# Will this change to a Trainium2 kernel pass its check?

The kernel runs 3 model parts in a row (beit, dsv2, gptneo) on the 8 cores of one Trainium2 chip. It is written with Tile and Bass and kept as a source tree under src/, which a build step joins into one file. The check builds it, runs it in the instruction-level simulator with the race detector on, and compares the outputs with a reference. The source before the change passes.

## The change

~~~diff
--- a/src/dsv2/attention.py
+++ b/src/dsv2/attention.py
@@ -1,9 +1,7 @@
 from concourse import mybir
 from src.common.consts import first_column
-from src.common.pe import accumulate, empty
 from src.common.softmax import attend
 ALU = mybir.AluOpType
-MIX = (5, 6, 5)
 def scale_residual(nc, c, t, s):
     g = first_column("dsv2_g_m")
     for m in range(2):
@@ -12,21 +10,23 @@
 def run(nc, arena, c, t, s, at):
     def scores(tiles):
         n = tiles[0]
-        i, h = n // 2, n % 2
+        h, i = n // 3, n % 3
         q, out = slice(i * 128, (i + 1) * 128), arena.bank(n % 3, 128 * (i + 1))
         nc.tensor.matmul(out, t.qn[:, h, q], t.kn[:, h, 0:128 * (i + 1)], start=True, stop=False)
         nc.tensor.matmul(out[:, q], c.eye[:], c.mask[:], start=False, stop=False)
         nc.tensor.matmul(out, t.qr[:, h, q], t.lat[:, 2:4 + 2 * i, 4, :], start=False, stop=True).then_inc(s.pe, 1)
-    def mix(i):
-        for h in range(2):
-            mm = accumulate(nc, arena.bank(MIX[i])[:, h * 128:(h + 1) * 128],
-                            ((t.v[:, r, h * 128:(h + 1) * 128], t.pt[:, h, r, i * 128:(i + 1) * 128]) for r in range(i + 1)))
+    def mix(h):
+        out = arena.bank(5 + h, 384)
+        for r in range(3):
+            mm = nc.tensor.matmul(out[:, r * 128:384], t.v[:, r, h * 128:(h + 1) * 128], t.pt[:, h, r, r * 128:384],
+                                  start=r == 0, stop=r == 2)
         mm.then_inc(s.pe, 1)
-    def leave(i):
-        empty(nc, s, True, (t.mixs0, t.mixs1, t.mixs2)[i][:], arena.bank(MIX[i], 256).rearrange("p (h c) -> p h c", h=2))
+    def leave(h):
+        nc.scalar.copy((t.mixs0, t.mixs1)[h][:], arena.bank(5 + h, 384)).then_inc(s.act, 1)
     nc.tensor.wait_ge(s.act, at[1])
     nc.tensor.wait_ge(s.dve, at[2])
-    return attend(nc, arena, c, s, at, [128, 128, 256, 256, 384, 384], (0, 1, 2), 1, scores, t.p, t.small[:, 4:28], (4, 7),
-                  lambda n: t.pt[:, n % 2, 0:n // 2 + 1, n // 2 * 128:n // 2 * 128 + 128], (1, 4),
-                  {0: (2, (0, 1)), 1: (4, (2, 3)), 2: (6, (4, 5))}, mix, leave)
+    (pe, act, dve, pool), left = attend(
+        nc, arena, c, s, at, [128, 256, 384] * 2, (0, 1, 2), 1, scores, t.p, t.small[:, 4:28], (4, 7),
+        lambda n: t.pt[:, n // 3, 0:n % 3 + 1, n % 3 * 128:n % 3 * 128 + 128], (1, 4), {0: (3, (1, 2)), 1: (6, (4, 5))}, mix, leave)
+    return (pe, act, dve, pool), left[0]
 
--- a/src/dsv2/out_proj.py
+++ b/src/dsv2/out_proj.py
@@ -8,11 +8,12 @@
     ss = arena.bank(2, 384)
     load = NUMBER["dsv2.wo"]
     nc.tensor.wait_ge(s.ring[load % RING], 16 * (load // RING + 1))
-    for m in range(2):
-        for kt in range(16):
-            mm = nc.tensor.matmul(arena.bank(m, 384), t.wo[:, kt, m * 128:(m + 1) * 128], t.mixall[:, kt // 2, kt % 2, :],
-                                  start=kt == 0, stop=kt == 15)
-            if kt == 15 or (m, kt) == (0, 3):
+    for h, mix in enumerate((t.mix0, t.mix1)):
+        for m in range(2):
+            for r in range(8):
+                mm = nc.tensor.matmul(arena.bank(m, 384), t.wo[:, 2 * r + h, m * 128:(m + 1) * 128], mix[:, r, :],
+                                      start=h == 0 and r == 0, stop=h == 1 and r == 7)
+            if h or m == 0:
                 mm.then_inc(s.pe, 1)
     for m, xgs in enumerate((t.xgs0, t.xgs1)):
         y = arena.bank(m, 384)
--- a/src/dsv2/plan.py
+++ b/src/dsv2/plan.py
@@ -21,7 +21,8 @@
     "dsv2.hT0": ("early", 0, [128, 8, 4, 64], BF16),
     "dsv2.hT1": ("early", 4096, [128, 8, 4, 64], BF16),
     "dsv2.lat": ("early", 8192, [128, 8, 5, 64], BF16),
-    "dsv2.mixall": ("early", 13312, [128, 8, 2, 384], BF16),
+    "dsv2.mix0": ("early", 13312, [128, 8, 384], BF16),
+    "dsv2.mix1": ("early", 19456, [128, 8, 384], BF16),
     "dsv2.resid": ("early", 25600, [128, 8, 2, 64], BF16),
     "dsv2.qn": ("early", 27648, [128, 2, 384], BF16),
     "dsv2.qr": ("early", 29184, [128, 2, 384], BF16),
@@ -30,9 +31,8 @@
     "dsv2.pt": ("early", 33792, [128, 2, 3, 384], BF16),
     "dsv2.p": ("early", 38400, [128, 3, 384], BF16),
     "dsv2.latv": ("act", 2048, [128, 4, 384], BF16),
-    "dsv2.mixs0": ("act", 5120, [128, 2, 128], BF16),
-    "dsv2.mixs1": ("act", 5632, [128, 2, 128], BF16),
-    "dsv2.mixs2": ("act", 6144, [128, 2, 128], BF16),
+    "dsv2.mixs0": ("act", 5120, [128, 384], BF16),
+    "dsv2.mixs1": ("act", 5888, [128, 384], BF16),
     "dsv2.x2T": ("raw", 24576, [128, 2, 384], F32),
     "dsv2.residg": ("act", 6656, [128, 2, 384], BF16),
     "dsv2.xgs0": ("act", 8448, [128, 384], BF16),
--- a/src/dsv2/stages.py
+++ b/src/dsv2/stages.py
@@ -8,8 +8,8 @@
 from src.gptneo import stages as gptneo
 def attention(k):
     nc, tc, arena, c, s, t, b = k.nc, k.tc, k.arena, k.c, k.s, k.d, k.b
-    land = [t.hT0, t.hT1, t.resid, t.lat, t.mixall]
-    with tc.collective(replica_groups=EVERY, shared_outs=[x[:] for x in land], sems=7) as cc:
+    land = [t.hT0, t.hT1, t.resid, t.lat, t.mix0, t.mix1]
+    with tc.collective(replica_groups=EVERY, shared_outs=[x[:] for x in land], sems=6) as cc:
         for n, (dst, src) in enumerate(((t.hT0, b.h00), (t.hT1, b.h01))):
             gather(cc, n, beit.flat(dst), src[:].rearrange("p k c -> p (k c)"))
         scatter(cc, 2, beit.flat(t.resid), b.y0T[:].rearrange("p d (s k) c -> p (d s) (k c)", k=2))
@@ -31,12 +31,12 @@
         with tc.tile_critical(name="dsv2_mix", done=done):
             warm(nc, arena, c, 0, 10)
             at = lift.run(nc, arena, c, t, s)
-            at, left = mix.run(nc, arena, c, t, s, at)
-            done.update({(s.act, left[i]): [x[:]] for i, x in enumerate((t.mixs0, t.mixs1, t.mixs2))})
-            settle(done, s, at, [t.lat, t.latv, t.lift, t.kn, t.v, t.qn, t.qr, t.p, t.pt, t.small, t.resid, t.residg,
+            at, first = mix.run(nc, arena, c, t, s, at)
+            done[(s.act, first)] = [t.mixs0[:]]
+            settle(done, s, at, [t.lat, t.latv, t.lift, t.kn, t.v, t.qn, t.qr, t.p, t.pt, t.small, t.mixs1, t.resid, t.residg,
                                  c.eye, c.ones, c.mask, c.cols_b, *arena.banks])
-        for i, src in enumerate((t.mixs0, t.mixs1, t.mixs2)):
-            gather(cc, 4 + i, t.mixall[:, :, :, i * 128:(i + 1) * 128], src[:], "R p h c -> S p R h c")
+        for h, (dst, src) in enumerate(((t.mix0, t.mixs0), (t.mix1, t.mixs1))):
+            gather(cc, 4 + h, dst[:], src[:])
         beit.rows(k)
 def experts(k):
     nc, tc, arena, c, s, t = k.nc, k.tc, k.arena, k.c, k.s, k.d
@@ -48,7 +48,7 @@
             warm(nc, arena, c, 3, 3)
             at = out_proj.run(nc, arena, c, t, s)
             done.update({(s.dve, 1): [t.xgs0[:]], (s.dve, 4): [t.xgs1[:]], (s.dve, 5): [t.x2T[:]]})
-            settle(done, s, at, [t.wo, t.mixall, t.resid, t.residg, t.x2T, t.sq, t.ssrow, c.ones, c.eye, c.cols_b,
+            settle(done, s, at, [t.wo, t.mix0, t.mix1, t.resid, t.residg, t.x2T, t.sq, t.ssrow, c.ones, c.eye, c.cols_b,
                                  *[arena.banks[i] for i in (0, 1, 2, 3)]])
         gather(cc, 0, t.xg0[:], t.xgs0[:])
         gather(cc, 1, t.xg1[:], t.xgs1[:])
~~~

## Review

The change regroups the dsv2 attention mix by head instead of by query block and calls the shared softmax helper with new tables. How does attend in src/common/softmax.py use the widths, banks, groups, mix and leave arguments, and which semaphore counts does it wait for?

~~~text
$ cat -n src/common/softmax.py | sed -n '1,80p'
1	from concourse import mybir
2	from src.common.pe import turn
3	from src.common.warm import warm
4	ALU = mybir.AluOpType
5	ACT = mybir.ActivationFunctionType
6	AX = mybir.AxisListType
7	def attend(nc, arena, c, s, at, widths, ring, group, scores, p, m, turned, dst, on_act, after, mix, leave, idle=None, fill=None):
8	    pe, act, dve, pool = at
9	    count, ahead = len(widths), len(ring) // group
10	    of_scores, of_exp, evac, left, due = {}, {}, {}, {}, []
11	    def form(g):
12	        tiles = range(g * group, min((g + 1) * group, count))
13	        scores(tiles)
14	        for i, n in enumerate(tiles):
15	            of_scores[n] = pe + i + 1
16	        return len(tiles)
17	    for g in range(ahead):
18	        pe += form(g)
19	    for n in range(-1, count + 1):
20	        if n + 1 < count:
21	            sb, pn, k = arena.bank(ring[(n + 1) % len(ring)], widths[n + 1]), p[:, (n + 1) % 3, 0:widths[n + 1]], 4 * n + 4
22	            nc.vector.wait_ge(s.pe, of_scores[n + 1])
23	            nc.vector.tensor_reduce(m[:, k:k + 1], sb, AX.X, ALU.max, negate=True).then_inc(s.dve, 1)
24	            dve += 1
25	            nc.scalar.wait_ge(s.dve, dve)
26	            nc.scalar.activation(pn, sb, ACT.Exp, bias=m[:, k:k + 1], scale=1.0, accum_out=m[:, k + 1:k + 2]).then_inc(s.act, 1)
27	            act += 1
28	            of_exp[n + 1] = act
29	        if 0 <= n < count:
30	            pn, k, w = p[:, n % 3, 0:widths[n]], 4 * n, widths[n]
31	            nc.vector.wait_ge(s.act, of_exp[n])
32	            nc.vector.reciprocal(m[:, k + 2:k + 3], m[:, k + 1:k + 2]).then_inc(s.dve, 1)
33	            nc.vector.wait_ge(s.dve, dve + 1)
34	            nc.vector.tensor_scalar(pn, pn, m[:, k + 2:k + 3], None, ALU.mult).then_inc(s.dve, 1)
35	            dve += 2
36	            nc.tensor.wait_ge(s.dve, dve)
37	            if n >= 2:
38	                nc.tensor.wait_ge(*evac[n - 2])
39	            tp = arena.bank16(turned[n % 2])
40	            turn(nc, tp, (pn[:, r * 128:(r + 1) * 128] for r in range(w // 128)), c.eye).then_inc(s.pe, 1)
41	            pe += 1
42	            of_turn = pe
43	            if (n + 1) % group == 0 and n + 1 + (ahead - 1) * group < count:
44	                pe += form((n + 1) // group + ahead - 1)
45	            if fill is not None:
46	                pe, act = fill(n, pe, act)
47	            if idle is not None:
48	                warm(nc, arena, c, idle, 1)
49	        for h, ready in due:
50	            nc.scalar.wait_ge(s.pe, ready)
51	            leave(h)
52	            act += 1
53	            left[h] = act
54	        due = []
55	        if n >= 1:
56	            w = widths[n - 1]
57	            src = arena.bank16(turned[(n - 1) % 2])[:, 0:w].rearrange("p (r t) -> p r t", t=128)
58	            if n - 1 in on_act:
59	                nc.scalar.wait_ge(s.pe, before_turn)
60	                nc.scalar.copy(dst(n - 1), src).then_inc(s.act, 1)
61	                act += 1
62	                evac[n - 1] = (s.act, act)
63	            else:
64	                nc.vector.wait_ge(s.pe, before_turn)
65	                nc.vector.tensor_copy(dst(n - 1), src).then_inc(s.dve, 1)
66	                dve += 1
67	                evac[n - 1] = (s.dve, dve)
68	        if n >= 0:
69	            before_turn = of_turn
70	        for h, (last, tiles) in after.items():
71	            if n == last:
72	                for i in tiles:
73	                    nc.tensor.wait_ge(*evac[i])
74	                mix(h)
75	                pe += 1
76	                due.append((h, pe))
77	    for h, ready in due:
78	        nc.scalar.wait_ge(s.pe, ready)
79	        leave(h)
80	        act += 1
~~~

Lines 70 to 76 of src/common/softmax.py make the tensor engine wait only for the listed evacuations before mix, and lines 77 to 80 drain the last group without setting left inside the lines read. What does attend return after line 80, and is left filled for group 0?

~~~text
$ cat -n src/common/softmax.py | sed -n '76,110p'
76	                due.append((h, pe))
77	    for h, ready in due:
78	        nc.scalar.wait_ge(s.pe, ready)
79	        leave(h)
80	        act += 1
81	        left[h] = act
82	    return (pe, act, dve, pool), left
~~~

Line 82 returns the counts and left, and line 53 fills left for group 0 in the loop. The change moves the tile list, the semaphore count of the collective and the done table in src/dsv2/stages.py. What surrounds these lines now, and how are gather, settle and done used there?

~~~text
$ cat -n src/dsv2/stages.py | sed -n '1,80p'
1	from contextlib import contextmanager
2	from src.beit import stages as beit
3	from src.common.exchange import EVERY, credit, gather, hold, scatter
4	from src.common.sems import settle
5	from src.common.warm import warm
6	from src.dsv2 import attention as mix
7	from src.dsv2 import config, down as out_sums, experts as hidden, finish as total, latents, lift, out_proj, query, weights
8	from src.gptneo import stages as gptneo
9	def attention(k):
10	    nc, tc, arena, c, s, t, b = k.nc, k.tc, k.arena, k.c, k.s, k.d, k.b
11	    land = [t.hT0, t.hT1, t.resid, t.lat, t.mixall]
12	    with tc.collective(replica_groups=EVERY, shared_outs=[x[:] for x in land], sems=7) as cc:
13	        for n, (dst, src) in enumerate(((t.hT0, b.h00), (t.hT1, b.h01))):
14	            gather(cc, n, beit.flat(dst), src[:].rearrange("p k c -> p (k c)"))
15	        scatter(cc, 2, beit.flat(t.resid), b.y0T[:].rearrange("p d (s k) c -> p (d s) (k c)", k=2))
16	        done = {}
17	        with tc.tile_critical(name="dsv2_entry", done=done):
18	            nc.sync.wait_ge(s.pe, 2)
19	            k.load(done, "dsv2.wu0", "dsv2.wg1")
20	            warm(nc, arena, c, 6, 4)
21	            at = latents.norm(nc, arena, c, t, s)
22	            at = latents.turn(nc, arena, c, t, s, at)
23	            done[(s.dve, at[2])] = [t.lsrc[:]]
24	            warm(nc, arena, c, 6, 7)
25	            query.first_half(nc, arena, t)
26	            at = query.second_half(nc, arena, t, s, at)
27	            settle(done, s, at, [t.wqc, t.latn, t.ktmp, t.krot, t.kcs, t.small, t.hT0, t.hT1, t.qn, t.qr, t.qtab,
28	                                 c.eye, c.ones, c.cols_b, c.eps6, *arena.banks])
29	        gather(cc, 3, beit.flat(t.lat), t.lsrc[:].rearrange("p k c -> p (k c)"))
30	        done = {}
31	        with tc.tile_critical(name="dsv2_mix", done=done):
32	            warm(nc, arena, c, 0, 10)
33	            at = lift.run(nc, arena, c, t, s)
34	            at, left = mix.run(nc, arena, c, t, s, at)
35	            done.update({(s.act, left[i]): [x[:]] for i, x in enumerate((t.mixs0, t.mixs1, t.mixs2))})
36	            settle(done, s, at, [t.lat, t.latv, t.lift, t.kn, t.v, t.qn, t.qr, t.p, t.pt, t.small, t.resid, t.residg,
37	                                 c.eye, c.ones, c.mask, c.cols_b, *arena.banks])
38	        for i, src in enumerate((t.mixs0, t.mixs1, t.mixs2)):
39	            gather(cc, 4 + i, t.mixall[:, :, :, i * 128:(i + 1) * 128], src[:], "R p h c -> S p R h c")
40	        beit.rows(k)
41	def experts(k):
42	    nc, tc, arena, c, s, t = k.nc, k.tc, k.arena, k.c, k.s, k.d
43	    with tc.collective(replica_groups=EVERY, shared_outs=[x[:] for x in (t.xg0, t.xg1, t.ssall, t.x2all)], sems=4) as cc:
44	        done = {}
45	        with tc.tile_critical(name="dsv2_out", done=done):
46	            nc.sync.wait_ge(s.pe, 1)
47	            k.load(done, "gptneo.k0", "gptneo.k1")
48	            warm(nc, arena, c, 3, 3)
49	            at = out_proj.run(nc, arena, c, t, s)
50	            done.update({(s.dve, 1): [t.xgs0[:]], (s.dve, 4): [t.xgs1[:]], (s.dve, 5): [t.x2T[:]]})
51	            settle(done, s, at, [t.wo, t.mixall, t.resid, t.residg, t.x2T, t.sq, t.ssrow, c.ones, c.eye, c.cols_b,
52	                                 *[arena.banks[i] for i in (0, 1, 2, 3)]])
53	        gather(cc, 0, t.xg0[:], t.xgs0[:])
54	        gather(cc, 1, t.xg1[:], t.xgs1[:])
55	        gather(cc, 2, t.ssall[:], t.ssrow[:], "R p c -> S (R p) c")
56	        gather(cc, 3, t.x2all[:], t.x2T[:, :, 368:384], "R p m c -> S p R m c")
57	    done = {}
58	    with tc.tile_critical(name="dsv2_x2rows", done=done):
59	        at = total.residual_rows(nc, arena, c, t, s)
60	        settle(done, s, at, [t.x2T, t.x2n, c.eye32, arena.banks[5], arena.banks[6]])
61	    gptneo.keys(k, 0)
62	    gptneo.keys(k, 1)
63	    done = {}
64	    with tc.tile_critical(name="dsv2_up", done=done):
65	        nc.sync.wait_ge(s.pe, 1)
66	        k.load(done, "dsv2.wu1", "gptneo.wo")
67	        warm(nc, arena, c, 7, 3)
68	        at = hidden.up(nc, arena, c, t, s)
69	        settle(done, s, at, [t.xg0, t.xg1, t.wg, t.wu, t.ssall, t.rst, t.rstg, t.gates, t.t1, t.t2, t.sil, t.hid, c.ones, c.eye, c.ones32,
70	                             c.eps6, *[arena.banks[i] for i in (0, 1, 2, 3, 4, 7)]])
71	@contextmanager
72	def sums(k):
73	    t, g = k.d, k.g
74	    land = [t.yall0, t.yall1, t.y16all, t.y1all0, t.y1all1, t.y1all2, g.mixall, g.oall]
75	    with k.tc.collective(replica_groups=EVERY, shared_outs=[x[:] for x in land] + [k.rows0[:, :]], sems=11) as cc:
76	        yield cc
77	def last_tokens(k, cc):
78	    nc, arena, s, t = k.nc, k.arena, k.s, k.d
79	    done = {}
80	    with k.tc.tile_critical(name="dsv2_last", done=done):
~~~

The change reorders the output projection in src/dsv2/out_proj.py and moves an early increment of the tensor engine's semaphore. What does each wait in this file protect?

~~~text
$ cat -n src/dsv2/out_proj.py | sed -n '1,60p'
1	from concourse import mybir
2	from src.common.consts import first_column
3	from src.common.order import NUMBER
4	from src.common.sems import RING
5	ALU = mybir.AluOpType
6	def run(nc, arena, c, t, s):
7	    g = first_column("dsv2_g_m")
8	    ss = arena.bank(2, 384)
9	    load = NUMBER["dsv2.wo"]
10	    nc.tensor.wait_ge(s.ring[load % RING], 16 * (load // RING + 1))
11	    for m in range(2):
12	        for kt in range(16):
13	            mm = nc.tensor.matmul(arena.bank(m, 384), t.wo[:, kt, m * 128:(m + 1) * 128], t.mixall[:, kt // 2, kt % 2, :],
14	                                  start=kt == 0, stop=kt == 15)
15	            if kt == 15 or (m, kt) == (0, 3):
16	                mm.then_inc(s.pe, 1)
17	    for m, xgs in enumerate((t.xgs0, t.xgs1)):
18	        y = arena.bank(m, 384)
19	        nc.vector.wait_ge(s.pe, m + 2)
20	        nc.vector.scalar_tensor_tensor(xgs[:], y, c.cols_b[:, g + m:g + m + 1], t.residg[:, m, :], ALU.mult, ALU.add).then_inc(s.dve, 1)
21	        nc.vector.tensor_tensor(t.x2T[:, m, :].rearrange("p (r c) -> p r c", r=6), y.rearrange("p (r c) -> p r c", r=6),
22	                                t.resid[:, 2:8, m, :], ALU.add).then_inc(s.dve, 1)
23	        nc.vector.wait_ge(s.dve, 3 * m + 2)
24	        nc.vector.tensor_tensor(t.sq[:, m, :], t.x2T[:, m, :], t.x2T[:, m, :], ALU.mult).then_inc(s.dve, 1)
25	    for m in range(2):
26	        nc.tensor.wait_ge(s.dve, 3 * m + 3)
27	        nc.tensor.matmul(ss, c.ones[:], t.sq[:, m, :], start=m == 0, stop=m == 1).then_inc(s.pe, 1)
28	    nc.scalar.wait_ge(s.pe, 5)
29	    nc.scalar.copy(t.ssrow[:], ss[0:1, :]).then_inc(s.act, 1)
30	    return 5, 1, 6, 0
~~~

In src/dsv2/out_proj.py line 19 waits for counts m + 2. The change places dsv2.mix0, mix1, mixs0 and mixs1 in the zones early and act of src/dsv2/plan.py. Which tiles lie beside them, and do any bytes overlap with the new sizes?

~~~text
$ cat -n src/dsv2/plan.py | sed -n '1,70p'
1	from src.common.arena import BF16, F32
2	TABLE = {
3	    "dsv2.wqr": ("raw", 0, [128, 16, 384], BF16),
4	    "dsv2.wkvr": ("raw", 12288, [128, 16, 576], BF16),
5	    "dsv2.wqc": ("attn", 0, [128, 8, 512], BF16),
6	    "dsv2.lift": ("attn", 17408, [128, 4, 512], BF16),
7	    "dsv2.wo": ("attn", 21504, [128, 16, 256], BF16),
8	    "dsv2.wg": ("gate", 0, [128, 16, 880], BF16),
9	    "dsv2.wu": ("up", 0, [128, 16, 880], BF16),
10	    "dsv2.wd": ("down", 0, [128, 7, 2048], BF16),
11	    "dsv2.diag": ("act", 2048, [128, 16, 128], BF16),
12	    "dsv2.qtab": ("const", 3200, [128, 384], F32),
13	    "dsv2.cs": ("const", 4736, [128, 3, 128], BF16),
14	    "dsv2.kcs": ("const", 5504, [64, 128], BF16),
15	    "dsv2.gates": ("const", 5760, [128, 2, 384], BF16),
16	    "dsv2.lsrc": ("const", 7296, [128, 5, 64], BF16),
17	    "dsv2.latn": ("const", 7936, [64, 512], BF16),
18	    "dsv2.krot": ("const", 8960, [64, 2, 64], BF16),
19	    "dsv2.ktmp": ("const", 9216, [64, 2, 64], F32),
20	    "dsv2.small": ("const", 9728, [128, 64], F32),
21	    "dsv2.hT0": ("early", 0, [128, 8, 4, 64], BF16),
22	    "dsv2.hT1": ("early", 4096, [128, 8, 4, 64], BF16),
23	    "dsv2.lat": ("early", 8192, [128, 8, 5, 64], BF16),
24	    "dsv2.mixall": ("early", 13312, [128, 8, 2, 384], BF16),
25	    "dsv2.resid": ("early", 25600, [128, 8, 2, 64], BF16),
26	    "dsv2.qn": ("early", 27648, [128, 2, 384], BF16),
27	    "dsv2.qr": ("early", 29184, [128, 2, 384], BF16),
28	    "dsv2.kn": ("early", 30720, [128, 2, 384], BF16),
29	    "dsv2.v": ("early", 32256, [128, 3, 256], BF16),
30	    "dsv2.pt": ("early", 33792, [128, 2, 3, 384], BF16),
31	    "dsv2.p": ("early", 38400, [128, 3, 384], BF16),
32	    "dsv2.latv": ("act", 2048, [128, 4, 384], BF16),
33	    "dsv2.mixs0": ("act", 5120, [128, 2, 128], BF16),
34	    "dsv2.mixs1": ("act", 5632, [128, 2, 128], BF16),
35	    "dsv2.mixs2": ("act", 6144, [128, 2, 128], BF16),
36	    "dsv2.x2T": ("raw", 24576, [128, 2, 384], F32),
37	    "dsv2.residg": ("act", 6656, [128, 2, 384], BF16),
38	    "dsv2.xgs0": ("act", 8448, [128, 384], BF16),
39	    "dsv2.xgs1": ("act", 9216, [128, 384], BF16),
40	    "dsv2.sq": ("act", 9984, [128, 2, 384], BF16),
41	    "dsv2.ssrow": ("act", 11520, [1, 384], F32),
42	    "dsv2.x2n": ("act", 5376, [128, 3, 256], F32),
43	    "dsv2.xg0": ("early", 0, [128, 8, 384], BF16),
44	    "dsv2.xg1": ("early", 6144, [128, 8, 384], BF16),
45	    "dsv2.x2all": ("early", 12288, [128, 8, 2, 16], F32),
46	    "dsv2.ssall": ("early", 40960, [8, 384], F32),
47	    "dsv2.rst": ("early", 27648, [128, 384], F32),
48	    "dsv2.rstg": ("early", 29184, [128, 2, 384], F32),
49	    "dsv2.t1": ("early", 32256, [128, 2, 384], F32),
50	    "dsv2.t2": ("early", 35328, [128, 2, 384], F32),
51	    "dsv2.sil": ("early", 38400, [128, 2, 384], BF16),
52	    "dsv2.hid": ("act", 0, [128, 7, 384], BF16),
53	    "dsv2.ysrc0": ("early", 13312, [128, 2048], BF16),
54	    "dsv2.ysrc1": ("early", 17408, [128, 2048], BF16),
55	    "dsv2.ysrc2": ("early", 21504, [128, 2048], BF16),
56	    "dsv2.yall0": ("gate", 0, [128, 8, 256], BF16),
57	    "dsv2.yall1": ("gate", 4096, [128, 8, 256], BF16),
58	    "dsv2.y16all": ("gate", 12288, [128, 8, 256], BF16),
59	    "dsv2.y1all0": ("up", 0, [128, 8, 256], BF16),
60	    "dsv2.y1all1": ("up", 4096, [128, 8, 256], BF16),
61	    "dsv2.y1all2": ("up", 8192, [128, 8, 256], BF16),
62	    "dsv2.four": ("up", 12288, [128, 4, 256], F32),
63	    "dsv2.y16r": ("gate", 20992, [128, 512], BF16),
64	    "dsv2.y16s": ("gate", 22016, [128, 16, 16], BF16),
65	    "dsv2.y1n0": ("gate", 25088, [128, 256], BF16),
66	    "dsv2.y1n1": ("gate", 25600, [128, 256], BF16),
67	    "dsv2.y1n2": ("gate", 26112, [128, 256], BF16),
68	}
~~~

The plan puts mix0 at early 13312 and mix1 at 19456, each 8*384*2 = 6144 bytes, ending at 25600 where resid begins, and mixs1 ends at act 6656 where residg begins. The change moves mixs1 from an own entry of done into the list of settle in src/dsv2/stages.py. How does settle in src/common/sems.py fill done, and which counts does each tile get?

~~~text
$ cat -n src/common/sems.py | sed -n '1,60p'
1	RING = 24
2	class Sems:
3	    def __init__(self, tc):
4	        self.pe, self.act, self.dve, self.pool, self.sp = (tc.alloc_semaphore(n) for n in ("pe", "act", "dve", "pool", "sp"))
5	        self.rows = tc.alloc_semaphore("rows")
6	        self.first = tc.alloc_semaphore("first")
7	        self.cols_a, self.cols_b = tc.alloc_semaphore("cols_a"), tc.alloc_semaphore("cols_b")
8	        self.ring = [tc.alloc_semaphore(f"ring{i}") for i in range(RING)]
9	def settle(done, s, at, tensors):
10	    for sem, value in zip((s.pe, s.act, s.dve, s.pool), at):
11	        if value:
12	            done.setdefault((sem, value), []).extend(x[:] for x in tensors)
~~~

settle extends done under final counts. The tensor engine is to write banks 5 and 6 in mix, after src/dsv2/lift.py in the same critical. Which banks does lift fill, which engine reads them, and what counts does it return for the waits on s.act and s.dve before attend in attention.py?

~~~text
$ cat -n src/dsv2/lift.py | sed -n '1,60p'
1	from src.common.order import NUMBER
2	from src.common.pe import accumulate, empty
3	from src.common.sems import RING
4	from src.dsv2.attention import scale_residual
5	def run(nc, arena, c, t, s):
6	    scale_residual(nc, c, t, s)
7	    nc.vector.tensor_copy(t.latv[:].rearrange("p k (r c) -> p k r c", r=6),
8	                          t.lat[:, 2:8, 0:4, :].rearrange("p r k c -> p k r c")).then_inc(s.dve, 1)
9	    load = NUMBER["dsv2.lift"]
10	    nc.tensor.wait_ge(s.ring[load % RING], 16 * (load // RING + 1))
11	    for h in range(2):
12	        out = arena.bank(3 + h, 384)
13	        accumulate(nc, out, ((t.lift[:, k, h * 256:h * 256 + 128], t.lat[:, 2:8, k, :]) for k in range(4))).then_inc(s.pe, 1)
14	        nc.scalar.wait_ge(s.pe, h + 1)
15	        empty(nc, s, True, t.kn[:, h, :], out)
16	    nc.tensor.wait_ge(s.dve, 1)
17	    for j in range(3):
18	        out = arena.bank((5, 6, 3)[j], 256)
19	        if j == 2:
20	            nc.tensor.wait_ge(s.act, 1)
21	        v = t.lift[:].rearrange("p k (h c) -> p k h c", h=2)[:, :, :, 128:256]
22	        accumulate(nc, out, ((t.latv[:, k, j * 128:(j + 1) * 128], v[:, k, :, :]) for k in range(4))).then_inc(s.pe, 1)
23	        nc.vector.wait_ge(s.pe, 3 + j)
24	        empty(nc, s, False, t.v[:, j, :], out)
25	    return 5, 2, 4, 0
~~~

In lift.py banks 5 and 6 are read by the vector engine at s.dve counts 2 and 3 (count 4 is its read of bank 3), and line 25 returns 5, 2, 4, 0, so the wait on s.dve before attend in attention.py covers them. Open hazards: shared bytes of mix0, mix1 and mixs1, and partial stop in banks 5 and 6. In attention.py the new mix would issue its last matmul with stop over columns 256 to 384 only, while start covers all 384 columns. Which files of the docs define what start and stop mean for PSUM?

~~~text
$ grep -rnE '\bstop\b.*(accum|psum|group|flag|bool)|accumulation group|zero region|zero_region|pending' docs
(library or docs, not printed)
~~~

The grep pointed to docs/trainium-docs/memories/02-psum.md lines 113 and 169: on hardware no effect of stop was observed, and the simulator's group check, which skip_group_check=True turns off for a matmul, allows one open group per bank and quadrant, closed by stop. What exactly makes the simulator object, in particular to a read of columns that the closing matmul did not write?

~~~text
$ cat -n docs/trainium-docs/memories/02-psum.md | sed -n '154,190p'
(library or docs, not printed)
~~~

The page says that, for matmuls without skip_group_check=True, the simulator allows one open group per bank and quadrant, closed by stop, and objects to a read of data of a still-open group; whether a closing matmul of 128 columns closes all 384 is not shown. Does any matmul in src already close a group with a stop over fewer columns than its start?

~~~text
$ grep -rnE stop= src
src/gptneo/norm.py:23:    nc.tensor.matmul(total, c.ones32[:], t.sums[:, 0, :], start=True, stop=True).then_inc(s.pe, 1)
src/gptneo/norm.py:36:    nc.tensor.matmul(var, c.ones32[:], t.sums[:, 2, :], start=True, stop=True).then_inc(s.pe, 1)
src/gptneo/attention.py:12:        mm = nc.tensor.matmul(sT[:, n:n + 1], t.kp[:, n // 16, n % 16, :], t.qb[:, n:n + 1], start=True, stop=True)
src/gptneo/attention.py:14:    nc.tensor.matmul(new, t.prod[:], c.ones32[:, 0:1], start=True, stop=True).then_inc(s.pe, 1)
src/gptneo/attention.py:50:    nc.tensor.matmul(share, c.ones32[0:32, :], t.diag[:], start=True, stop=True).then_inc(s.pe, 1)
src/gptneo/attention.py:53:        mm = nc.tensor.matmul(out[:, n:n + 1], t.vp[:, n // 16, n % 16, :], t.pT[:, n:n + 1], start=True, stop=True)
src/gptneo/out_proj.py:14:        mm = nc.tensor.matmul(out, t.mixall[:, k // 2, (k % 2) * 16:(k % 2) * 16 + 16], t.wo[:, k, :], start=k == 0, stop=k == 15)
src/gptneo/out_proj.py:16:            nc.tensor.matmul(out[:, m * 128:(m + 1) * 128], t.xr[:, m, :], c.eye[:], start=False, stop=False)
src/common/warm.py:3:        nc.tensor.matmul(arena.bank(bank), c.ones[:], c.eye[:].unsqueeze(1).broadcast_to([128, 4, 128]), start=True, stop=True)
src/common/pe.py:4:        mm = nc.tensor.matmul(out, w, x, start=i == 0, stop=i == len(terms) - 1)
src/beit/mlp.py:14:            mm = nc.tensor.matmul(arena.bank(UP[m]), t.wup[:, k, m * 128:(m + 1) * 128], t.hall0[:, :, i, :], start=i == 0, stop=False)
src/beit/mlp.py:19:            mm = nc.tensor.matmul(arena.bank(UP[m]), t.wup[:, k, m * 128:(m + 1) * 128], t.hall1[:, :, i, :], start=False, stop=i == 3)
src/beit/mlp.py:36:            mm = nc.tensor.matmul(out, t.wdn[:, k, f * 128:(f + 1) * 128], t.hid[:, k, :], start=k == 0, stop=k == 3)
src/beit/finish.py:27:        row = nc.tensor.matmul(arena.bank(6, 64), c.ones[:], t.sq[:, k, :], start=k == 0, stop=k == 7)
src/beit/finish.py:28:        col = nc.tensor.matmul(arena.bank(7, 1, rows=64), t.sq[:, k, :], c.ones[:, 0:1], start=k == 0, stop=k == 7)
src/beit/attention.py:17:            nc.tensor.matmul(arena.bank(SCORES[n % 4]), c.flip[:], t.hank[:, n % 2, lo:lo + 512], start=True, stop=False)
src/beit/attention.py:20:            nc.tensor.matmul(arena.bank(SCORES[n % 4]), t.qT[own[n % 2], q], t.kT[own[n % 2], :], start=False, stop=True).then_inc(s.pe, 1)
src/beit/attention.py:24:                mm = nc.tensor.matmul(arena.banks[4][own[h], :], t.v[:, r, own[h]], t.pt[:, h, r, :], start=r == 0, stop=r == 3)
src/beit/out_proj.py:24:                                  start=k == 0, stop=k == 7)
src/beit/out_proj.py:41:    nc.tensor.matmul(both, c.halves[:], t.aggr[:, 0, :], start=True, stop=True).then_inc(s.pe, 1)
src/beit/qkv.py:20:            mm = nc.tensor.matmul(arena.bank(bank), w[:, k, :], t.hT[:, k, :], start=k == 0, stop=k == 7)
src/dsv2/down.py:12:                                  start=kk == 0, stop=kk == 6)
src/dsv2/experts.py:17:    nc.tensor.matmul(ss, c.ones32[0:8, :], t.ssall[:], start=True, stop=True).then_inc(s.pe, 1)
src/dsv2/query.py:8:            nc.tensor.matmul(arena.bank(bank, 384), t.wqc[:, k, n * 128:(n + 1) * 128], t.hT0[:, 2:8, k, :], start=k == 0, stop=False)
src/dsv2/query.py:14:            mm = nc.tensor.matmul(out, t.wqc[:, 4 + k, n * 128:(n + 1) * 128], t.hT1[:, 2:8, k, :], start=False, stop=k == 3)
src/dsv2/latents.py:18:                                      start=k == 0 and half == 0, stop=k == 7 and half == 1)
src/dsv2/attention.py:17:        nc.tensor.matmul(out, t.qn[:, h, q], t.kn[:, h, 0:128 * (i + 1)], start=True, stop=False)
src/dsv2/attention.py:18:        nc.tensor.matmul(out[:, q], c.eye[:], c.mask[:], start=False, stop=False)
src/dsv2/attention.py:19:        nc.tensor.matmul(out, t.qr[:, h, q], t.lat[:, 2:4 + 2 * i, 4, :], start=False, stop=True).then_inc(s.pe, 1)
src/dsv2/weights.py:23:        nc.tensor.matmul(out, t.diag[:, k, :], t.wqr[:, k, :], start=True, stop=False)
src/dsv2/weights.py:24:        nc.tensor.matmul(out, t.diag[:, 8 + k, :], t.wqr[:, 8 + k, :], start=False, stop=True).then_inc(s.pe, 1)
src/dsv2/out_proj.py:14:                                  start=kt == 0, stop=kt == 15)
src/dsv2/out_proj.py:27:        nc.tensor.matmul(ss, c.ones[:], t.sq[:, m, :], start=m == 0, stop=m == 1).then_inc(s.pe, 1)
~~~

The stop lines of src show starts and stops over one common region, so the narrower stop of the new mix has no precedent there. What do the docs say of waits at the entry of a critical, of its done table, and of tensors that share addresses?

~~~text
$ grep -rnE 'tile_critical|done=|alloc_sbuf_tensor_at' docs
(library or docs, not printed)
~~~

The docs grep pointed to docs/trainium-docs/programming-models/02-tile.md lines 118 to 160: what do they say of entry waits, done values and aliases?

~~~text
$ cat -n docs/trainium-docs/programming-models/02-tile.md | sed -n '116,168p'
(library or docs, not printed)
~~~

Lines 147 to 161 of 02-tile.md showed that, for a section with done=, listed values count from the entry, an instruction of the body is kept behind whatever came before it on its operands' tensors, and code after the section that needs what the body did with a listed tile is held until that tile's value is reached, or all its values if it stands under several keys. Tensors that alloc_sbuf_tensor_at placed on shared bytes under different names count as aliases; their accesses are ordered at the edges of a body and outside it, not between instructions within it. The extent of a close by stop over 128 columns stays open, because no line read states it beyond bank and quadrant. Does the check accept the changed kernel?

## Verdict

1. The change groups the mix by head: two tiles of 384 tokens, two gathers, and an output projection that finishes head 0 before head 1.
2. Memory: mix0 and mix1 fill early 13312 to 25600, mixs0 and mixs1 act 5120 to 6656, exactly the old ranges (plan.py 24, 33 to 37). Tensors placed by alloc_sbuf_tensor_at on shared bytes under different names are aliases, whose accesses Tile orders at a body's edges and outside it, also where the bytes differ (02-tile.md 154).
3. Reads of pt: mix(0) at n=3 waits for evac[1] on act and evac[2] on dve; mix(1) at n=6 for evac[4] and evac[5]. Evacuations 0 and 3 precede on dve (softmax.py 55 to 74). Columns from r*128 are written by blocks i >= r.
4. Banks 5 and 6: lift reads them on dve at counts 2 and 3 (lift.py 7 to 25), covered by the wait for s.dve count 4 before attend in attention.py. Neither is reused by a second mix.
5. Counts: left[0] follows exp(5), act order is kept; mixs1 settles at the final counts. In out_proj three increments still precede the waits 2 and 3 (line 19).
6. Weightiest risk, open: stop covers only columns 256 to 384. 02-psum.md 169 describes one open group per bank and quadrant, closed by stop, so the whole group likely closes. Interleaved groups in banks 0 and 1 are separate. Verdict: passes.

Forecast: passes.

## The check

~~~text
tile_stack_beit_dsv2_gptneo.py: 46 modules, 1670 lines
Relative error of output 0 in the simulator: 3.509e-03
Relative error of output 1 in the simulator: 5.953e-03
Relative error of output 2 in the simulator: 6.323e-03
1 passed
~~~

## What the pass rests on

The run printed 1 passed with the group closed over columns 256 to 384. The wait of mix(0) on evac[2] stands out, since turn(3) already waits for evac[1] by softmax.py lines 37 and 38. Does the simulator source show when an instruction's writes take effect?

~~~text
$ grep -rnE 'RaceCondition|potentially conflicting|uninitialized|race_detect' lib/concourse/bass_interp.py
(library or docs, not printed)
~~~

How does the after table now read in the changed attention.py?

~~~text
$ cat -n src/dsv2/attention.py | sed -n '10,35p'
10	def run(nc, arena, c, t, s, at):
11	    def scores(tiles):
12	        n = tiles[0]
13	        h, i = n // 3, n % 3
14	        q, out = slice(i * 128, (i + 1) * 128), arena.bank(n % 3, 128 * (i + 1))
15	        nc.tensor.matmul(out, t.qn[:, h, q], t.kn[:, h, 0:128 * (i + 1)], start=True, stop=False)
16	        nc.tensor.matmul(out[:, q], c.eye[:], c.mask[:], start=False, stop=False)
17	        nc.tensor.matmul(out, t.qr[:, h, q], t.lat[:, 2:4 + 2 * i, 4, :], start=False, stop=True).then_inc(s.pe, 1)
18	    def mix(h):
19	        out = arena.bank(5 + h, 384)
20	        for r in range(3):
21	            mm = nc.tensor.matmul(out[:, r * 128:384], t.v[:, r, h * 128:(h + 1) * 128], t.pt[:, h, r, r * 128:384],
22	                                  start=r == 0, stop=r == 2)
23	        mm.then_inc(s.pe, 1)
24	    def leave(h):
25	        nc.scalar.copy((t.mixs0, t.mixs1)[h][:], arena.bank(5 + h, 384)).then_inc(s.act, 1)
26	    nc.tensor.wait_ge(s.act, at[1])
27	    nc.tensor.wait_ge(s.dve, at[2])
28	    (pe, act, dve, pool), left = attend(
29	        nc, arena, c, s, at, [128, 256, 384] * 2, (0, 1, 2), 1, scores, t.p, t.small[:, 4:28], (4, 7),
30	        lambda n: t.pt[:, n // 3, 0:n % 3 + 1, n % 3 * 128:n % 3 * 128 + 128], (1, 4), {0: (3, (1, 2)), 1: (6, (4, 5))}, mix, leave)
31	    return (pe, act, dve, pool), left[0]
~~~

Line 30 of attention.py holds the after table with (3, (1, 2)); the grep in lib/concourse/bass_interp.py pointed to imports and worker handling, and did not show when writes take effect. Do the docs say whether the simulator performs an instruction's reads and writes at its start or its end, and how that meets the race detector?

~~~text
$ grep -rnE '[Rr]ace detector.{0,160}(start|end|read|order|before|raise)|(simulator|CoreSim|interpreter).{0,80}(executes|performs|takes effect|at its start|at its end|when it starts|when it ends|retire)' docs
(library or docs, not printed)
~~~

The docs grep did not show when the simulator performs reads and writes; 02-psum.md line 206 says that its race detector raises PsumBankConflict when two engines access one bank and quadrant without an order, whichever bytes they touch. Closest to the change stands the wait for evac[2] in the after table. Does the check still pass when mix(0) waits for evac[1] alone?

The entry 2 in (3, (1, 2)) makes the tensor engine wait until the vector engine has copied the turned block 2 into t.pt[:, 0, 0:3, 256:384]. That copy follows the normalising of tile 3 on the vector engine, while turn(3) waits only for that normalising and for evac[1]. Without the entry, the first matmul of mix(0), which reads all 384 columns of t.pt[:, 0, 0, :], has no order with the copy, so the race detector should report the pair on the pt tile.

~~~diff
--- a/src/dsv2/attention.py
+++ b/src/dsv2/attention.py
@@ -27,6 +27,6 @@
     nc.tensor.wait_ge(s.dve, at[2])
     (pe, act, dve, pool), left = attend(
         nc, arena, c, s, at, [128, 256, 384] * 2, (0, 1, 2), 1, scores, t.p, t.small[:, 4:28], (4, 7),
-        lambda n: t.pt[:, n // 3, 0:n % 3 + 1, n % 3 * 128:n % 3 * 128 + 128], (1, 4), {0: (3, (1, 2)), 1: (6, (4, 5))}, mix, leave)
+        lambda n: t.pt[:, n // 3, 0:n % 3 + 1, n % 3 * 128:n % 3 * 128 + 128], (1, 4), {0: (3, (1,)), 1: (6, (4, 5))}, mix, leave)
     return (pe, act, dve, pool), left[0]
 
~~~

Data race: the run likely stops with a RaceCondition between the vector copy into dsv2.pt and the tensor engine's matmul in mix(0), attention.py line 21; a read of foreign bytes is the less likely form.

~~~text
tile_stack_beit_dsv2_gptneo.py: 46 modules, 1670 lines
E   concourse.bass_interp.WorkerRaceCondition: Worker process crashed during simulation: 1 (exit code 1), 4 (exit code 1), 5 (exit code 1), 6 (exit code 1), 8 (exit code 1)
E   Worker 1 raised bass_rust.RaceCondition: Single-core race (core 0)
E   READ(timed_kernel/dsv2.pt_185) without proper synchronization with prior op WRITE(timed_kernel/dsv2.pt_185) which is DVE instruction #148, but this READ is only synchronized with DVE instructions through #147.
E   Prior Instruction I-1426 : DVE TensorCopy wait:S[pe]>=79 out=[dt.bfloat16@timed_kernel/dsv2.pt_185_set+256:[[2304, 128], [384, 3], [1, 128]]] in=[dt.bfloat16@bank4_set:[[1024, 128], [1, 384]]]  update:S[dve]++1 layer=timed_kernel
E   Current Instruction I-1428 :  PE Matmult wait:S[act]>=63 out=[dt.float32@bank5_set:[[512, 128], [1, 384]]] in=[dt.bfloat16@timed_kernel/dsv2.pt_185_set:[[2304, 128], [1, 384]], dt.bfloat16@timed_kernel/dsv2.v_184_set:[[768, 128], [1, 128]]] start_tensor_calc=True stop_tensor_calc=False tile_size=(128, 128) tile_position=(0, 0)  layer=timed_kernel
E   Prior WRITE AP: PhysicalAccessPattern(ap=[[2304, 128], [384, 3], [1, 128]], offset=256, dtype=dt.bfloat16, dynamic_ap_info=None, memref='timed_kernel/dsv2.pt_185', memsetref='timed_kernel/dsv2.pt_185_set', shape_register=None, bass_ap=None)
E   Current READ AP: PhysicalAccessPattern(ap=[[2304, 128], [1, 384]], offset=0, dtype=dt.bfloat16, dynamic_ap_info=None, memref='timed_kernel/dsv2.pt_185', memsetref='timed_kernel/dsv2.pt_185_set', shape_register=None, bass_ap=None)
E   Shadow view of prior WRITE:993
E   Shadow view of current READ:994
E   Prior Instruction Traceback:
E     File "test_sim_stack_beit_dsv2_gptneo.py", line 1161, in test_tile_stack_beit_dsv2_gptneo
E       _rtest()
E     File "test_sim_stack_beit_dsv2_gptneo.py", line 867, in test_tile_stack_beit_dsv2_gptneo
E       _ret = tile_stack_beit_dsv2_gptneo_kernel(tc, ins, outs)
E     File "src/main.py:6, in tile_stack_beit_dsv2_gptneo_kernel
E       schedule__run(tc, ins, outs)
E     File "src/schedule.py:31, in schedule__run
E       dsv2_stages__attention(k)
E     File "src/dsv2/stages.py:34, in dsv2_stages__attention
E       at, first = dsv2_attention__run(nc, arena, c, t, s, at)
E     File "src/dsv2/attention.py:28, in dsv2_attention__run
E       (pe, act, dve, pool), left = common_softmax__attend(
E     File "src/common/softmax.py:65, in common_softmax__attend
E       nc.vector.tensor_copy(dst(n - 1), src).then_inc(s.dve, 1)
E   Current Instruction Traceback:
E     File "test_sim_stack_beit_dsv2_gptneo.py", line 1161, in test_tile_stack_beit_dsv2_gptneo
E       _rtest()
E     File "test_sim_stack_beit_dsv2_gptneo.py", line 867, in test_tile_stack_beit_dsv2_gptneo
E       _ret = tile_stack_beit_dsv2_gptneo_kernel(tc, ins, outs)
E     File "src/main.py:6, in tile_stack_beit_dsv2_gptneo_kernel
E       schedule__run(tc, ins, outs)
E     File "src/schedule.py:31, in schedule__run
E       dsv2_stages__attention(k)
E     File "src/dsv2/stages.py:34, in dsv2_stages__attention
E       at, first = dsv2_attention__run(nc, arena, c, t, s, at)
E     File "src/dsv2/attention.py:28, in dsv2_attention__run
E       (pe, act, dve, pool), left = common_softmax__attend(
E     File "src/common/softmax.py:74, in common_softmax__attend
E       mix(h)
E     File "src/dsv2/attention.py:21, in mix
E       mm = nc.tensor.matmul(out[:, r * 128:384], t.v[:, r, h * 128:(h + 1) * 128], t.pt[:, h, r, r * 128:384],
E   caused by RuntimeError: in instruction I-1428: OpDebugInfo(OpDebugInfoData { op_name: None, tensorizer_id: None, filename: Some("tile_stack_beit_dsv2_gptneo.py"), lineno: Some(876), bass_funcname: Some("dsv2_attention__run.<locals>.mix"), kernel_name: Some("test_tile_stack_beit_dsv2_gptneo:timed_kernel"), 
E   (The other workers' errors are in this exception's `raised`, and on stderr.)
1 failed
~~~

## Why

In the changed kernel that passes, the tensor engine waits for evac[1] and evac[2] (src/common/softmax.py line 73) before mix(0) of src/dsv2/attention.py. evac[2] is the s.dve count of the vector copy into dsv2.pt, columns 256 to 384, head 0. With entry 2 removed, the run stopped with a RaceCondition: the first matmul of mix(0) was synchronized with DVE instructions through #147, and the copy was #148. The runs do not isolate the waits of mix(1), the narrower stop in banks 5 and 6, the done entry for mixs0, the two gathers or the s.pe increments in src/dsv2/out_proj.py.

In the dsv2 attention of both passing versions, each mix followed a wait for the newest evacuation into dsv2.pt that it reads; without that wait for head 0, the matmul raced with the copy.

Read before the verdict: src/common/softmax.py:1-80, src/common/softmax.py:76-110, src/dsv2/stages.py:1-80, src/dsv2/out_proj.py:1-60, src/dsv2/plan.py:1-70, src/common/sems.py:1-60, src/dsv2/lift.py:1-60, docs/trainium-docs/memories/02-psum.md:154-190, docs/trainium-docs/programming-models/02-tile.md:116-168.
